# Will this change to a Trainium2 kernel pass its check?

The kernel runs 3 model parts in a row (fnetl, yuan, dsdec) on the 8 cores of one Trainium2 chip. It is written with Tile and Bass and kept as a source tree under src/, which a build step joins into one file. The check builds it, runs it in the instruction-level simulator with the race detector on, and compares the outputs with a reference. The source before the change passes.

## The change

~~~diff
--- a/src/dsdec/loads.py
+++ b/src/dsdec/loads.py
@@ -13,13 +13,11 @@
     return out
 def latent(kit, place, name):
     return Load(place, kit.arena[place], kit.arena[place][:], kit.ins[name][:, :, :].rearrange("(k p) h e -> p k (h e)", k=KC))
-def early(kit):
+def plan(kit):
     a, ins, out = kit.arena, kit.ins, angles(kit)
     out += [latent(kit, "WUK", "dsdec_w_uk"), latent(kit, "WUV", "dsdec_w_uv")]
     out += layout.load(kit, "WQ3", "dsdec_w_q") + layout.load(kit, "WKV", "dsdec_w_kv")
-    return out + [Load("GCR", a["GCR"], a["GCR"][:, :], ins["dsdec_g_c"][:].unsqueeze(0).to_broadcast([3, 512]))]
-def plan(kit):
-    a, ins, out = kit.arena, kit.ins, sequence(kit, 2)
+    out.append(Load("GCR", a["GCR"], a["GCR"][:, :], ins["dsdec_g_c"][:].unsqueeze(0).to_broadcast([3, 512])))
     src = ins["dsdec_w_o"]
     out += [Load("WO3", a["WO3"], a["WO3"][:, h, :], src[128 * h : 128 * h + 128, :]) for h in range(2)]
     out += layout.paired(layout.load(kit, "WG3", "dsdec_w_gate", 4), layout.load(kit, "WU3", "dsdec_w_up", 4))
--- a/src/dsdec/stage_cache.py
+++ b/src/dsdec/stage_cache.py
@@ -21,10 +21,10 @@
         if fed and n == FED_AFTER:
             kit.stream.feed(**fed, after=(pe, pe.n))
         left.append((line, line.tick(copy(dst, out))))
-def turn(kit, b, fill=0):
+def turn(kit, b, fill=0, **fed):
     a, pe, act, dve = kit.arena, kit.pe, kit.act, kit.dve
     with kit.section(f"dsdec_turn{b}") as s:
-        turn_tiles(kit, (4, 7, 5, 6), sequence_jobs(kit, b))
+        turn_tiles(kit, (4, 7, 5, 6), sequence_jobs(kit, b), **fed)
         if fill:
             kit.fill(s, 3, fill)
         s.last()
--- a/src/fnetl/stage_norm.py
+++ b/src/fnetl/stage_norm.py
@@ -24,6 +24,7 @@
         for m in range(KD):
             ins = nc.tensor.transpose(rows[:, 128 * m : 128 * m + 128], a["Y0T"][:, m, :], a["CB"][:, :128])
         pe.hold(nc.scalar, pe.tick(ins))
+        kit.stream.feed(until="ROT0", after=(pe, pe.n))
         act.tick(nc.scalar.copy(a["Y0R"][:ROWS, :], rows))
         kit.fill(s, 4, 26)
         s.ends(act, a["Y0R"])
--- a/src/schedule.py
+++ b/src/schedule.py
@@ -21,8 +21,8 @@
 def run(tc, ins, outs):
     kit = Kit(tc, ins, outs)
     kit.stream.plan(
-        fnetl_loads.plan(kit), yuan_loads.plan(kit), dsdec_loads.sequence(kit, 1), dsdec_loads.sequence(kit, 0),
-        yuan_loads.gate_up(kit, 1), dsdec_loads.early(kit), yuan_loads.down(kit), dsdec_loads.plan(kit),
+        fnetl_loads.plan(kit), yuan_loads.plan(kit), *(dsdec_loads.sequence(kit, b) for b in (1, 0, 2)),
+        yuan_loads.gate_up(kit, 1), yuan_loads.down(kit), dsdec_loads.plan(kit),
     )
     fnetl(kit)
     yuan(kit)
@@ -32,9 +32,9 @@
     return (gather(flat(kit.arena[f"{name}{part}"]), kit.arena[f"IN{part}"][:]) for part in range(2))
 def scatter_parts(kit):
     return (scatter(kit.arena[f"OUT{part}"][:], kit.arena[f"SUM{part}"][:]) for part in range(2))
-def store(kit, out, rows):
-    for _ in kit.exchange.on_root([mybir.EngineType.SP]):
-        kit.nc.sync.dma_start(out, rows)
+def store(kit, engine, out, rows):
+    for _ in kit.exchange.on_root([engine.engine]):
+        engine.dma_start(out, rows)
 def fnetl(kit):
     a, exchange = kit.arena, kit.exchange
     stage_rows.run(kit, kit.nc.scalar.partition_id())
@@ -53,10 +53,12 @@
         stage_cache.turn(kit, 1, fill=10)
         yuan_norm.run(kit)
         exchange.start(*halves(kit, "H2T"), gather(a["LNR"][:, 80:120], a["RATE"][:]))
-        stage_cache.turn(kit, 0)
+        stage_cache.turn(kit, 0, until="ROT2")
         exchange.arrive(block=True)
     yuan_ffn.first(kit)
     yuan_ffn.run(kit)
+    send(to_root(a["Y0R"][:80, :], a["Y0G"][:], lambda r: a["Y0G"][:, r, :]))
+    store(kit, kit.nc.gpsimd, kit.outs[0][:, :].rearrange("(r p) f -> p r f", r=8), a["Y0G"][:])
     last_rows = [gather(flat(a[f"P24{part}"]), a[f"GX{part}"][:]) for part in range(2)]
     rows = [scatter(a[f"OUT{part}"][:], a[f"IN{part}"][:]) for part in range(2)]
     send(*(x for pair in zip(last_rows, rows) for x in pair))
@@ -72,14 +74,14 @@
     send(*(scatter_rows(a["CTX"][32 * b : 32 * b + 16, :], a["GC"][8 * b : 8 * b + 8]) for b in range(3)))
     stage_finish.run(kit, 1)
     stage_out.run(kit)
-    y0, y1 = a["Y0G"], a["Y1G"]
-    rows = [to_root(a["Y0R"][:80, :], y0[:], lambda r: y0[:, r, :])]
-    rows += [to_root(a[f"Y1R{h}"][:40, :], y1[:, :, h], lambda r, h=h: y1[:, r, h, :]) for h in range(2)]
-    send(gather(flat(a["OS"]), a["GO"][:]), *rows)
-    store(kit, kit.outs[0][:, :].rearrange("(r p) f -> p r f", r=8), y0[:])
-    store(kit, kit.outs[1][:, :].rearrange("(r p) (h f) -> p r h f", r=8, h=2), y1[:])
-    dsdec_ffn.run(kit)
-    send(*(to_root(flat(a[f"FS{part}"]), a[f"IN{part}"][:], lambda r, part=part: a[f"IN{part}"][:, r, 0:192]) for part in range(2)))
+    y1 = a["Y1G"]
+    rows = [to_root(a[f"Y1R{h}"][:40, :], y1[:, :, h], lambda r, h=h: y1[:, r, h, :]) for h in range(2)]
+    sums = [to_root(flat(a[f"FS{h}"]), a[f"IN{h}"][:], lambda r, h=h: a[f"IN{h}"][:, r, 0:192]) for h in range(2)]
+    with kit.exchange.over(a["GO"], *(part.dst for part in rows + sums)):
+        send(gather(flat(a["OS"]), a["GO"][:]), *rows)
+        store(kit, nc.sync, kit.outs[1][:, :].rearrange("(r p) (h f) -> p r h f", r=8, h=2), y1[:])
+        dsdec_ffn.run(kit)
+        send(*sums)
     dsdec_finish.run(kit)
     for part in range(2):
         cols = slice(1024 * part, 1024 * part + 1024)
--- a/src/yuan/attend.py
+++ b/src/yuan/attend.py
@@ -76,7 +76,6 @@
         return self.kit.pe.tick(ins)
 def run(kit, s, output):
     nc, a, pe, act, dve = kit.nc, kit.arena, kit.pe, kit.act, kit.dve
-    kit.stream.feed(until="ROT0", after=(kit.pool, kit.pool.tick(nc.gpsimd.nop())))
     p, heads = Projection(kit, s), [Head(kit, 0), Head(kit, 1)]
     for j in range(4):
         p.raw(j)
@@ -128,7 +127,6 @@
     turned = heads[1].turned_leave(full, dve, nc.vector)
     pe.hold(nc.scalar, mixed)
     act.hold(nc.tensor, act.tick(nc.scalar.copy(a["MIX"][:, 0, :], a.bank(MIXED[0], T))))
-    kit.stream.hold(nc.tensor, "WO")
     for m in range(AHEAD // 2):
         output(0, m)
     dve.hold(nc.tensor, turned)
--- a/src/yuan/stage_ffn.py
+++ b/src/yuan/stage_ffn.py
@@ -38,7 +38,9 @@
         kit.stream.feed(until="WO3", after=(kit.pool, kit.pool.tick(nc.gpsimd.nop())))
         for m in range(AHEAD, 4):
             products(kit, m, 0)
-            products(kit, m, 1)
+            ins = products(kit, m, 1)
+        pe.hold(nc.gpsimd, pe.tick(ins))
+        kit.pool.tick(nc.gpsimd.nop())
         for quarter in (2, 3):
             kit.stream.hold(nc.tensor, f"GATE1:{quarter - 2}", f"UP1:{quarter - 2}")
             for m in range(4 if quarter == 2 else 1):
~~~

## Review

The change moves one stream feed and adds another, moves a store and puts it on gpsimd, and adds an exchange.over block. Which files does src/ hold?

~~~text
$ wc -l src/*
    1 src/NAME
  206 src/build.py
   33 src/common/arena.py
   60 src/common/constants.py
   24 src/common/evacuate.py
   72 src/common/exchange.py
   13 src/common/fold.py
   25 src/common/kit.py
   14 src/common/layout.py
   13 src/common/lines.py
   47 src/common/norm.py
  157 src/common/plan.py
   32 src/common/section.py
   50 src/common/stream.py
   24 src/dsdec/config.py
   28 src/dsdec/loads.py
   42 src/dsdec/new_token.py
   22 src/dsdec/small_norm.py
  116 src/dsdec/stage_attend.py
   56 src/dsdec/stage_cache.py
   19 src/dsdec/stage_enter.py
   65 src/dsdec/stage_ffn.py
   24 src/dsdec/stage_finish.py
   31 src/dsdec/stage_out.py
   50 src/dsdec/stage_queries.py
   13 src/fnetl/config.py
   66 src/fnetl/dft.py
   17 src/fnetl/loads.py
   98 src/fnetl/stage_ffn.py
   34 src/fnetl/stage_norm.py
   31 src/fnetl/stage_rows.py
    5 src/main.py
   86 src/schedule.py
  138 src/yuan/attend.py
   20 src/yuan/config.py
   24 src/yuan/enter.py
   22 src/yuan/loads.py
   40 src/yuan/prepare.py
   79 src/yuan/project.py
   23 src/yuan/stage_attention.py
   95 src/yuan/stage_ffn.py
   25 src/yuan/stage_finish.py
   40 src/yuan/stage_norm.py
 2080 total
~~~

The listing shows 43 files, 42 of them Python, with the stream, exchange and placement plan under src/common. How does src/common/stream.py order its loads, its feed limits and its waits?

~~~text
$ cat -n src/common/stream.py | sed -n '1,50p'
1	from collections import namedtuple
2	RING = 12
3	Load = namedtuple("Load", "key target dst src")
4	Ticket = namedtuple("Ticket", "section sem value")
5	def kilobytes(load):
6	    return load.dst.free_nbytes() / 1024
7	class Stream:
8	    def __init__(self, tc):
9	        self.nc = tc.nc
10	        self.sems = [tc.alloc_semaphore(f"stream_{i}") for i in range(RING)]
11	        self.counts = [0] * RING
12	        self.turn = 0
13	        self.section = None
14	        self.pending, self.tickets = [], {}
15	        self.side, self.side_count = tc.alloc_semaphore("stream_side"), 0
16	    def enter(self, section):
17	        self.section, self.counts, self.side_count = section, [0] * RING, 0
18	    def plan(self, *lists):
19	        for loads in lists:
20	            self.pending += loads
21	    def feed(self, size=None, *, until=None, after=None):
22	        if after:
23	            after[0].hold(self.nc.sync, after[1])
24	        if until:
25	            size = sum(map(kilobytes, self.pending[: 1 + max(i for i, x in enumerate(self.pending) if x.key == until)]))
26	        while self.pending and size >= kilobytes(self.pending[0]) - 0.01:
27	            load = self.pending.pop(0)
28	            size -= kilobytes(load)
29	            self.start(load)
30	    def aside(self, engine, loads):
31	        for load in loads:
32	            engine.dma_start(load.dst, load.src).then_inc(self.side, 16)
33	        self.side_count += 16 * len(loads)
34	        for load in loads:
35	            self.section.at(self.side, self.side_count, (load.target,))
36	            self.tickets[load.key] = [Ticket(self.section, self.side, self.side_count)]
37	    def start(self, load):
38	        engine = self.nc.sync
39	        i = self.turn % RING
40	        self.turn += 1
41	        if self.counts[i]:
42	            engine.wait_ge(self.sems[i], self.counts[i])
43	        engine.dma_start(load.dst, load.src).then_inc(self.sems[i], 16)
44	        self.counts[i] += 16
45	        self.section.at(self.sems[i], self.counts[i], (load.target,))
46	        self.tickets.setdefault(load.key, []).append(Ticket(self.section, self.sems[i], self.counts[i]))
47	    def hold(self, engine, *keys):
48	        for ticket in (t for key in keys for t in self.tickets[key]):
49	            if ticket.section is self.section:
50	                engine.wait_ge(ticket.sem, ticket.value)
~~~

The listing shows src/schedule.py with 86 lines. In what order do the stages, exchanges and stores run before the change?

~~~text
$ cat -n src/schedule.py | sed -n '1,80p'
1	from concourse import mybir
2	from src.common.exchange import gather, scatter, scatter_rows, scatter_tokens, to_root
3	from src.common.kit import Kit
4	from src.dsdec import config as dsdec_config
5	from src.dsdec import loads as dsdec_loads
6	from src.dsdec import stage_attend, stage_cache, stage_enter, stage_out, stage_queries
7	from src.dsdec import stage_ffn as dsdec_ffn
8	from src.dsdec import stage_finish as dsdec_finish
9	from src.fnetl import config as fnetl_config
10	from src.fnetl import loads as fnetl_loads
11	from src.fnetl import stage_ffn, stage_norm, stage_rows
12	from src.yuan import config as yuan_config
13	from src.yuan import loads as yuan_loads
14	from src.yuan import prepare, stage_attention, stage_finish
15	from src.yuan import stage_ffn as yuan_ffn
16	from src.yuan import stage_norm as yuan_norm
17	def spec():
18	    return {**fnetl_config.SPEC, **yuan_config.SPEC, **dsdec_config.SPEC}
19	def flat(t):
20	    return t[:].rearrange("p m t -> p (m t)")
21	def run(tc, ins, outs):
22	    kit = Kit(tc, ins, outs)
23	    kit.stream.plan(
24	        fnetl_loads.plan(kit), yuan_loads.plan(kit), dsdec_loads.sequence(kit, 1), dsdec_loads.sequence(kit, 0),
25	        yuan_loads.gate_up(kit, 1), dsdec_loads.early(kit), yuan_loads.down(kit), dsdec_loads.plan(kit),
26	    )
27	    fnetl(kit)
28	    yuan(kit)
29	    dsdec(kit)
30	    assert not kit.stream.pending, kit.stream.pending[0].key
31	def halves(kit, name):
32	    return (gather(flat(kit.arena[f"{name}{part}"]), kit.arena[f"IN{part}"][:]) for part in range(2))
33	def scatter_parts(kit):
34	    return (scatter(kit.arena[f"OUT{part}"][:], kit.arena[f"SUM{part}"][:]) for part in range(2))
35	def store(kit, out, rows):
36	    for _ in kit.exchange.on_root([mybir.EngineType.SP]):
37	        kit.nc.sync.dma_start(out, rows)
38	def fnetl(kit):
39	    a, exchange = kit.arena, kit.exchange
40	    stage_rows.run(kit, kit.nc.scalar.partition_id())
41	    exchange.send(*halves(kit, "X1B"))
42	    stage_ffn.run(kit)
43	    with exchange.over(*a.get("SUM0", "SUM1", "GZ", "RATEZ")):
44	        exchange.send(*scatter_parts(kit))
45	        prepare.turn_angles(kit, (4, 5))
46	        stage_norm.run(kit)
47	        exchange.send(gather(flat(a["ZR"]), a["GZ"][:]), gather(a["LNZ"][:, 40:80], a["RATEZ"][:]))
48	def yuan(kit):
49	    a, exchange, send = kit.arena, kit.exchange, kit.exchange.send
50	    with exchange.over(*a.get("SUM0", "SUM1", "IN0", "IN1", "RATE")):
51	        stage_attention.run(kit)
52	        send(*scatter_parts(kit))
53	        stage_cache.turn(kit, 1, fill=10)
54	        yuan_norm.run(kit)
55	        exchange.start(*halves(kit, "H2T"), gather(a["LNR"][:, 80:120], a["RATE"][:]))
56	        stage_cache.turn(kit, 0)
57	        exchange.arrive(block=True)
58	    yuan_ffn.first(kit)
59	    yuan_ffn.run(kit)
60	    last_rows = [gather(flat(a[f"P24{part}"]), a[f"GX{part}"][:]) for part in range(2)]
61	    rows = [scatter(a[f"OUT{part}"][:], a[f"IN{part}"][:]) for part in range(2)]
62	    send(*(x for pair in zip(last_rows, rows) for x in pair))
63	def dsdec(kit):
64	    nc, a, send = kit.nc, kit.arena, kit.exchange.send
65	    stage_cache.run(kit)
66	    stage_enter.run(kit)
67	    stage_queries.run(kit)
68	    send(scatter_tokens(a["QS"][:], a["GQ"][:]))
69	    stage_finish.run(kit, 0)
70	    kit.tc.no_sync_barrier()
71	    stage_attend.run(kit)
72	    send(*(scatter_rows(a["CTX"][32 * b : 32 * b + 16, :], a["GC"][8 * b : 8 * b + 8]) for b in range(3)))
73	    stage_finish.run(kit, 1)
74	    stage_out.run(kit)
75	    y0, y1 = a["Y0G"], a["Y1G"]
76	    rows = [to_root(a["Y0R"][:80, :], y0[:], lambda r: y0[:, r, :])]
77	    rows += [to_root(a[f"Y1R{h}"][:40, :], y1[:, :, h], lambda r, h=h: y1[:, r, h, :]) for h in range(2)]
78	    send(gather(flat(a["OS"]), a["GO"][:]), *rows)
79	    store(kit, kit.outs[0][:, :].rearrange("(r p) f -> p r f", r=8), y0[:])
80	    store(kit, kit.outs[1][:, :].rearrange("(r p) (h f) -> p r h f", r=8, h=2), y1[:])
~~~

The listing shows src/common/plan.py with 157 lines. Where are the tiles placed, and which of them share bytes?

~~~text
$ cat -n src/common/plan.py | sed -n '1,80p'
1	from concourse import mybir
2	bf, f32 = mybir.dt.bfloat16, mybir.dt.float32
3	REGIONS = {
4	    "K": 7552,
5	    "A": 44032,
6	    "B": 32768,
7	    "C": 24576,
8	    "D": 16384,
9	    "F": 27648,
10	    "H": 12288,
11	    "OUT": 10240,
12	    "IN": 10240,
13	    "W1": 2560,
14	    "W2": 6144,
15	    "W6": 4864,
16	    "W7": 1280,
17	    "W8": 1280,
18	    "W9": 1664,
19	    "W11": 4096,
20	    "W12": 768,
21	    "W13": 2304,
22	}
23	PLACES = {
24	    "CB": ("K", 0, (128, 640), bf),
25	    "ONES_B": ("K", 1280, (128, 128), bf),
26	    "IDF": ("K", 1536, (128, 128), f32),
27	    "VECB": ("K", 2048, (128, 108), bf),
28	    "YGA": ("K", 2272, (128, 16), f32),
29	    "EPS": ("K", 2336, (128, 1), f32),
30	    "TURN3": ("K", 2368, (128, 2), bf),
31	    "COS2": ("K", 2400, (128, 320), bf),
32	    "SIN2": ("K", 3040, (128, 320), bf),
33	    "M3": ("K", 3680, (128, 128), bf),
34	    "STAT": ("K", 4064, (128, 64), f32),
35	    "LNR": ("K", 4320, (128, 160), f32),
36	    "GCR": ("K", 4960, (3, 512), bf),
37	    "QP": ("K", 5984, (128, 5, 3, 32), bf),
38	    "MASK": ("K", 7488, (128, 1), f32),
39	    "ZERO": ("K", 6976, (128, 256), bf),
40	    "X": ("A", 0, (128, 5, 1024), bf),
41	    "CD": ("A", 10240, (128, 8, 1024), bf),
42	    "SD": ("A", 26624, (128, 8, 1024), bf),
43	    "CT": ("C", 0, (128, 2, 640), bf),
44	    "X1R": ("C", 0, (128, 8, 80), f32),
45	    "CTT": ("C", 2560, (128, 5, 160), bf),
46	    "PT": ("C", 4160, (128, 8, 2, 80), bf),
47	    "XO": ("C", 6720, (128, 1024), bf),
48	    "TABF": ("C", 8768, (128, 512), f32),
49	    "VECR": ("C", 10816, (128, 128), bf),
50	    "CSN": ("C", 11584, (80, 2, 4, 64), bf),
51	    "Y0R": ("W11", 2048, (128, 1024), bf),
52	    "H1": ("C", 15360, (128, 4, 640), bf),
53	    "WU1": ("D", 0, (128, 8, 512), bf),
54	    "WD1": ("D", 8192, (128, 4, 1024), bf),
55	    "FOLD": ("H", 0, (128, 4, 256), bf),
56	    "VS": ("W1", 0, (128, 8, 80), f32),
57	    "CV": ("W2", 0, (128, 8, 80), f32),
58	    "SQ": ("W2", 2560, (128, 8, 80), bf),
59	    "X1B0": ("W2", 3840, (128, 4, 80), bf),
60	    "X1B1": ("W2", 4480, (128, 4, 80), bf),
61	    "VB": ("W7", 0, (128, 8, 80), bf),
62	    "Y0T": ("W8", 0, (128, 8, 80), bf),
63	    "Y0G": ("D", 0, (80, 8, 1024), bf),
64	    "SUM0": ("H", 2048, (128, 8, 320), bf),
65	    "SUM1": ("H", 7168, (128, 8, 320), bf),
66	    "OUT0": ("OUT", 0, (128, 8, 320), bf),
67	    "OUT1": ("OUT", 5120, (128, 8, 320), bf),
68	    "IN0": ("IN", 0, (128, 8, 320), bf),
69	    "IN1": ("IN", 5120, (128, 8, 320), bf),
70	    "GATE0": ("A", 0, (128, 8, 688), bf),
71	    "UP0": ("A", 11008, (128, 8, 688), bf),
72	    "GATE1": ("A", 22016, (128, 8, 688), bf),
73	    "UP1": ("A", 33024, (128, 8, 688), bf),
74	    "WQ": ("B", 0, (128, 16, 256), bf),
75	    "WK": ("B", 8192, (128, 16, 256), bf),
76	    "WV": ("B", 16384, (128, 16, 256), bf),
77	    "WO": ("B", 24576, (128, 2, 2048), bf),
78	    "WDN": ("C", 0, (128, 6, 2048), bf),
79	    "ZR": ("W12", 0, (128, 8, 40), bf),
80	    "LNZ": ("K", 4960, (128, 80), f32),
~~~

The first 80 lines of plan.py put Y0G at D 0 and WDN at C 0; stream.py shows that the planned loads queue on nc.sync in list order. Which other tiles share D, IN, K and W11?

~~~text
$ cat -n src/common/plan.py | sed -n '80,157p'
80	    "LNZ": ("K", 4960, (128, 80), f32),
81	    "RATEZ": ("W9", 0, (128, 8, 40), f32),
82	    "CRS": ("W1", 0, (128, 2, 320), f32),
83	    "GZ": ("C", 2560, (128, 8, 320), bf),
84	    "GZC": ("C", 7680, (128, 8, 320), bf),
85	    "PTT": ("D", 0, (128, 2, 3, 320), bf),
86	    "V": ("D", 3840, (128, 3, 256), bf),
87	    "P": ("D", 5376, (128, 2, 3, 320), bf),
88	    "QK": ("D", 9216, (128, 4, 320), bf),
89	    "AB": ("D", 11776, (128, 2, 2, 320), bf),
90	    "MIX": ("D", 14336, (128, 2, 320), bf),
91	    "X2": ("W1", 0, (128, 16, 40), f32),
92	    "GT": ("W2", 0, (128, 2, 2, 320), bf),
93	    "RATE": ("W7", 0, (128, 8, 40), f32),
94	    "SQ2": ("W2", 2560, (128, 16, 40), bf),
95	    "H2T0": ("W2", 3840, (128, 8, 40), bf),
96	    "H2T1": ("W2", 4480, (128, 8, 40), bf),
97	    "HID": ("W6", 0, (128, 6, 320), bf),
98	    "SG": ("W9", 0, (128, 2, 320), bf),
99	    "Y1T0": ("W8", 0, (128, 8, 40), bf),
100	    "Y1T1": ("W8", 640, (128, 8, 40), bf),
101	    "Y1G": ("B", 0, (40, 8, 2, 1024), bf),
102	    "Y1R0": ("W11", 0, (128, 1024), bf),
103	    "Y1R1": ("OUT", 8192, (128, 1024), bf),
104	    "XM": ("W11", 0, (128, 16, 24), bf),
105	    "P240": ("W7", 0, (128, 8, 24), bf),
106	    "P241": ("W7", 384, (128, 8, 24), bf),
107	    "WG3": ("A", 0, (128, 16, 684), bf),
108	    "WU3": ("A", 21888, (128, 16, 684), bf),
109	    "LATT0": ("B", 0, (128, 4, 1024), bf),
110	    "LATT1": ("B", 8192, (128, 4, 1024), bf),
111	    "LATT2": ("B", 16384, (128, 4, 1024), bf),
112	    "ROTT0": ("B", 24576, (128, 1024), bf),
113	    "ROTT1": ("B", 26624, (128, 1024), bf),
114	    "ROTT2": ("B", 28672, (128, 1024), bf),
115	    "WQ3": ("D", 0, (128, 16, 384), bf),
116	    "WKV": ("D", 12288, (128, 16, 72), bf),
117	    "LAT0": ("F", 0, (128, 8, 512), bf),
118	    "LAT1": ("F", 8192, (128, 8, 512), bf),
119	    "LAT2": ("F", 16384, (128, 8, 512), bf),
120	    "ROT0": ("F", 24576, (128, 8, 64), bf),
121	    "ROT1": ("F", 25600, (128, 8, 64), bf),
122	    "ROT2": ("F", 26624, (128, 8, 64), bf),
123	    "WUK": ("H", 0, (128, 4, 256), bf),
124	    "WUV": ("H", 2048, (128, 4, 256), bf),
125	    "WUKT": ("B", 30720, (128, 2, 512), bf),
126	    "WO3": ("H", 4096, (128, 2, 2048), bf),
127	    "GX0": ("W2", 0, (128, 8, 192), bf),
128	    "GX1": ("W2", 3072, (128, 8, 192), bf),
129	    "X3T": ("W12", 0, (128, 16, 24), bf),
130	    "GO": ("OUT", 0, (128, 8, 384), bf),
131	    "X4": ("W1", 0, (128, 16, 24), f32),
132	    "DR": ("W2", 0, (128, 576), f32),
133	    "SQ3": ("W2", 2560, (128, 16, 24), bf),
134	    "H3T": ("W2", 3840, (128, 16, 24), bf),
135	    "PR": ("W6", 0, (128, 1040), bf),
136	    "PRT": ("W6", 2080, (128, 9, 96), bf),
137	    "CTX": ("W6", 3808, (128, 512), bf),
138	    "OS": ("W7", 0, (128, 16, 24), bf),
139	    "Y2T": ("W8", 0, (128, 16, 24), bf),
140	    "SG3": ("W9", 0, (128, 6, 24), bf),
141	    "GT3": ("W2", 0, (128, 2, 6, 24), f32),
142	    "FS0": ("W9", 576, (128, 8, 24), bf),
143	    "FS1": ("W9", 960, (128, 8, 24), bf),
144	    "HID3": ("W9", 1344, (128, 6, 24), bf),
145	    "Y2R0": ("W11", 0, (128, 1024), bf),
146	    "Y2R1": ("W11", 2048, (128, 1024), bf),
147	    "QS": ("OUT", 0, (24, 1224), bf),
148	    "GQ": ("OUT", 2464, (24, 1224), bf),
149	    "KT": ("W13", 0, (128, 3), bf),
150	    "GC": ("OUT", 6144, (24, 2, 512), bf),
151	    "GCT": ("W13", 1152, (128, 2, 4, 24), bf),
152	    "QB": ("W13", 1920, (128, 4, 24), bf),
153	    "MX3": ("W13", 2112, (128, 2, 24), bf),
154	    "LNT": ("W13", 2208, (128, 5, 3), bf),
155	    "PD": ("W13", 2240, (128, 3), bf),
156	    "LNB": ("W13", 64, (3, 512), bf),
157	}
~~~

The listing shows src/dsdec/loads.py with 28 lines. In what order do the loads stand, and with which keys?

~~~text
$ cat -n src/dsdec/loads.py | sed -n '1,28p'
1	from src.common import layout
2	from src.common.stream import Load
3	from src.dsdec.config import HID, KC, TILES
4	def sequence(kit, b):
5	    a, ins = kit.arena, kit.ins
6	    whole = ins["dsdec_lat_past"][b].rearrange("(p t) c -> p t c", t=TILES)
7	    out = [Load(f"LAT{b}", a[f"LAT{b}"], a[f"LAT{b}"][:, t : t + 4], whole[:, t : t + 4]) for t in (0, 4)]
8	    return out + [Load(f"ROT{b}", a[f"ROT{b}"], a[f"ROT{b}"][:], ins["dsdec_rot_past"][b].rearrange("(p t) c -> p t c", t=TILES))]
9	def angles(kit):
10	    t, out = kit.arena["TURN3"], []
11	    for c, name in enumerate(("dsdec_cos", "dsdec_sin")):
12	        out += [Load("TURN3", t, t[32 * h : 32 * h + 32, c : c + 1], kit.ins[name][:, :].rearrange("o e -> e o")) for h in range(2)]
13	    return out
14	def latent(kit, place, name):
15	    return Load(place, kit.arena[place], kit.arena[place][:], kit.ins[name][:, :, :].rearrange("(k p) h e -> p k (h e)", k=KC))
16	def early(kit):
17	    a, ins, out = kit.arena, kit.ins, angles(kit)
18	    out += [latent(kit, "WUK", "dsdec_w_uk"), latent(kit, "WUV", "dsdec_w_uv")]
19	    out += layout.load(kit, "WQ3", "dsdec_w_q") + layout.load(kit, "WKV", "dsdec_w_kv")
20	    return out + [Load("GCR", a["GCR"], a["GCR"][:, :], ins["dsdec_g_c"][:].unsqueeze(0).to_broadcast([3, 512]))]
21	def plan(kit):
22	    a, ins, out = kit.arena, kit.ins, sequence(kit, 2)
23	    src = ins["dsdec_w_o"]
24	    out += [Load("WO3", a["WO3"], a["WO3"][:, h, :], src[128 * h : 128 * h + 128, :]) for h in range(2)]
25	    out += layout.paired(layout.load(kit, "WG3", "dsdec_w_gate", 4), layout.load(kit, "WU3", "dsdec_w_up", 4))
26	    wd, src = a["WDN"], ins["dsdec_w_down"]
27	    out += [Load("WD3", wd, wd[:, k, :], src[128 * k : 128 * k + 128, :]) for k in range(5)]
28	    return out + [Load("WD3", wd, wd[: HID - 640, 5, :], src[640:HID, :])]
~~~

stream.py shows that feed takes a size or a key and that hold waits only inside one section. Where in src are feed and stream.hold used?

~~~text
$ grep -rnE 'feed\(|stream\.|FED|fed\b' src
src/schedule.py:23:    kit.stream.plan(
src/schedule.py:30:    assert not kit.stream.pending, kit.stream.pending[0].key
src/common/section.py:10:        self.kit.stream.enter(self)
src/common/stream.py:21:    def feed(self, size=None, *, until=None, after=None):
src/common/constants.py:42:    kit.stream.aside(engine, loads + extra)
src/common/constants.py:44:    nc, dve, a, hold = kit.nc, kit.dve, kit.arena, kit.stream.hold
src/common/constants.py:53:    kit.stream.hold(nc.tensor, "VECR")
src/fnetl/stage_rows.py:14:        kit.stream.feed(until="WU1:1")
src/fnetl/stage_ffn.py:50:    kit.stream.hold(nc.tensor, "WD1:0", "WD1:1")
src/fnetl/stage_ffn.py:86:        kit.stream.feed(until="CSN", after=(pe, 3))
src/fnetl/dft.py:7:    nc, a, pe, act, dve, hold = kit.nc, kit.arena, kit.pe, kit.act, kit.dve, kit.stream.hold
src/dsdec/stage_cache.py:6:FED_AFTER = 4
src/dsdec/stage_cache.py:7:def turn_tiles(kit, banks, jobs, **fed):
src/dsdec/stage_cache.py:21:        if fed and n == FED_AFTER:
src/dsdec/stage_cache.py:22:            kit.stream.feed(**fed, after=(pe, pe.n))
src/yuan/stage_ffn.py:38:        kit.stream.feed(until="WO3", after=(kit.pool, kit.pool.tick(nc.gpsimd.nop())))
src/yuan/stage_ffn.py:43:            kit.stream.hold(nc.tensor, f"GATE1:{quarter - 2}", f"UP1:{quarter - 2}")
src/yuan/stage_ffn.py:68:        kit.stream.feed(10.8, after=(pe, full))
src/yuan/stage_ffn.py:89:        kit.stream.hold(nc.tensor, "WDN")
src/yuan/stage_finish.py:11:            kit.stream.feed(until="WD3", after=(kit.pool, sent))
src/yuan/prepare.py:15:                kit.stream.hold(nc.scalar, place)
src/yuan/prepare.py:26:        kit.stream.feed(13.6, after=(pe, pe.n))
src/yuan/attend.py:79:    kit.stream.feed(until="ROT0", after=(kit.pool, kit.pool.tick(nc.gpsimd.nop())))
src/yuan/attend.py:131:    kit.stream.hold(nc.tensor, "WO")
~~~

plan.py puts Y0G at D 0 with 16384 bytes and WQ3 and WKV in the same D; yuan/stage_ffn.py line 38 feeds through WO3 before the new Y0G send. Where does src/dsdec/stage_queries.py read WQ3 and WKV?

~~~text
$ cat -n src/dsdec/stage_queries.py | sed -n '1,50p'
1	from concourse import mybir
2	from src.common import norm
3	from src.dsdec import small_norm
4	from src.dsdec.config import B, DOWN, HEAD_ROW, KD, LATENT, SCALE
5	MULT = mybir.AluOpType.mult
6	def run(kit):
7	    nc, a, pe, act, dve = kit.nc, kit.arena, kit.pe, kit.act, kit.dve
8	    with kit.section("dsdec_queries") as s:
9	        x3, h = a["X3T"][:], a["H3T"]
10	        scaled = small_norm.scaled(kit, s, x3, "dsdec_g_a")
11	        dve.hold(nc.tensor, scaled)
12	        heads = a.bank(0, 4 * B).rearrange("p (j t) -> p j t", j=4)
13	        for j, (first, count) in enumerate(((0, 128), (192, 128), (128, 64), (320, 64))):
14	            for k in range(KD):
15	                w = a["WQ3"][:, k, first : first + count]
16	                ins = nc.tensor.matmul(heads[:count, j, :], w, h[:, k, :], start=k == 0, stop=k == KD - 1)
17	            if j == 0:
18	                known, rate = small_norm.rate(kit, x3, a.bank(7, B))
19	                known_rows, rate_rows = small_norm.rate_of_rows(kit, a.bank(6, 1, rows=B))
20	        pe.hold(nc.vector, pe.tick(ins))
21	        act.hold(nc.vector, known)
22	        nc.vector.tensor_tensor(a["QB"][:, 0:2, :], heads[:, 0:2, :], norm.over(rate, 2), MULT)
23	        raw = dve.tick(nc.vector.tensor_tensor(a["QB"][:64, 2:4, :], heads[:64, 2:4, :], norm.over(rate[:64], 2), MULT))
24	        down = a.bank(1, DOWN, rows=B)
25	        for k in range(KD):
26	            ins = nc.tensor.matmul(down, h[:, k, :], a["WKV"][:, k, :], start=k == 0, stop=k == KD - 1)
27	        pe.hold(nc.scalar, pe.tick(ins))
28	        act.hold(nc.scalar, known_rows)
29	        row = a["QS"]
30	        act.tick(nc.scalar.mul(row[:, 2 * HEAD_ROW :], down, rate_rows))
31	        dve.hold(nc.tensor, raw)
32	        for head in range(2):
33	            latent = a.bank(2 + head, LATENT, rows=B)
34	            ins = nc.tensor.matmul(latent, a["QB"][:, head, :], a["WUKT"][:, head, :], start=True, stop=True)
35	            line, engine = (dve, nc.vector) if head else (act, nc.scalar)
36	            scaled = nc.vector.tensor_scalar_mul if head else nc.scalar.mul
37	            pe.hold(engine, pe.tick(ins))
38	            line.tick(scaled(row[:, HEAD_ROW * head : HEAD_ROW * head + LATENT], latent, SCALE))
39	        turned = a.bank(4, 128, rows=B).rearrange("p (h e) -> p h e", h=2)
40	        for head in range(2):
41	            ins = nc.tensor.matmul(turned[:, head, :], a["QB"][:64, 2 + head, :], a["M3"][:64, 0:64], start=True, stop=True)
42	        pe.hold(nc.scalar, pe.tick(ins))
43	        act.tick(nc.scalar.mul(row[:, : 2 * HEAD_ROW].rearrange("p (h c) -> p h c", h=2)[:, :, LATENT:], turned, SCALE))
44	        s.ends(act, row)
45	        s.ends(dve, row)
46	        s.last()
47	        s.ends(pe, *a.get("SQ3", "ONES_B", "H3T", "WQ3", "WKV", "WUKT", "QB", "M3"))
48	        s.ends(act, *a.get("X3T", "SQ3", "LNR", "EPS", "STAT"))
49	        s.ends(dve, *a.get("X3T", "H3T", "LNR", "VECB", "QB"))
50	        s.ends_all(pe, act, dve)
~~~

The order of the loads in the middle of the list depends on src/yuan/loads.py. Which tiles do its plan, gate_up and down lists fill?

~~~text
$ cat -n src/yuan/loads.py | sed -n '1,22p'
1	from src.common import layout
2	from src.common.stream import Load
3	from src.yuan.config import HID
4	def angles(kit):
5	    csn = kit.arena["CSN"]
6	    return [
7	        Load("CSN", csn, csn[:, c], kit.ins[name][:, :].rearrange("(i p) e -> p i e", i=4))
8	        for c, name in enumerate(("yuan_cos", "yuan_sin"))
9	    ]
10	def plan(kit):
11	    out = []
12	    for place, name in (("WK", "yuan_w_k"), ("WQ", "yuan_w_q"), ("WV", "yuan_w_v")):
13	        out += layout.load(kit, place, name)
14	    out += angles(kit) + layout.load(kit, "WO", "yuan_w_o")
15	    return out + gate_up(kit, 0)
16	def gate_up(kit, half):
17	    gate, up = (layout.load(kit, f"{place}{half}", name, 2, 8 * half) for place, name in (("GATE", "yuan_w_gate"), ("UP", "yuan_w_up")))
18	    return layout.paired(gate, up)
19	def down(kit):
20	    wd, src = kit.arena["WDN"], kit.ins["yuan_w_down"]
21	    out = [Load("WDN", wd, wd[:, k, :], src[128 * k : 128 * k + 128, :]) for k in range(5)]
22	    return out + [Load("WDN", wd, wd[at : at + HID - 640, 5, :], src[640:HID, :]) for at in (0, 64)]
~~~

stage_queries.py lines 16 and 26 read WQ3 and WKV. Do library files hold a check of a read against the tensor that last wrote its bytes, under the words for aliases or for a last write?

~~~text
$ grep -rnE '(last|since|been) (written|wrote)|was written (by|as|through|under)|read.*(of|from) (bytes|memory).*(tensor|alias)|StaleRead|ClobberedRead|check_uninitialized_reads' lib/concourse
(library or docs, not printed)
~~~

The grep pointed to lib/concourse/bass_interp_rust.pyi lines 453 to 465 and 1131 to 1170, where a read check against the tensor that last wrote the bytes is declared, on by default. What exactly does it refuse?

~~~text
$ cat -n lib/concourse/bass_interp_rust.pyi | sed -n '445,490p'
(library or docs, not printed)
~~~

The stub lines showed a check, on by default and switched off where a run does not test its data, that raises when a read meets unwritten bytes or bytes last written through another tensor; they did not say whether a remote write counts in it. Still open is the lost WO wait: WO is 8192 bytes by plan.py line 77, ahead of GATE0. In which section does the 13.6 feed of src/yuan/prepare.py start it?

~~~text
$ cat -n src/yuan/prepare.py | sed -n '1,40p'
1	from concourse import mybir
2	from src.common.constants import vec
3	from src.yuan.config import KZ
4	ALU = mybir.AluOpType
5	RING = 4
6	class FoldHalves:
7	    def __init__(self, kit, places):
8	        self.kit, self.todo, self.added = kit, [(place, k) for place in places for k in range(KZ)], []
9	    def steps(self, count):
10	        kit, nc = self.kit, self.kit.nc
11	        for _ in range(min(count, len(self.todo))):
12	            (place, k), n = self.todo.pop(0), len(self.added)
13	            w, high = kit.arena[place], kit.arena["FOLD"][:, n % RING, :]
14	            if k == 0:
15	                kit.stream.hold(nc.scalar, place)
16	            if n >= RING:
17	                kit.dve.hold(nc.scalar, self.added[n - RING])
18	            scale = kit.arena["YGA"][:, k + KZ : k + KZ + 1]
19	            kit.act.hold(nc.vector, kit.act.tick(nc.scalar.mul(high, w[:, k + KZ, :], scale)))
20	            gain = vec(kit, "yuan_g_a")[:, k : k + 1]
21	            self.added.append(kit.dve.tick(nc.vector.scalar_tensor_tensor(w[:, k, :], w[:, k, :], gain, high, ALU.mult, ALU.add)))
22	def turn_angles(kit, banks):
23	    nc, a, pe, dve = kit.nc, kit.arena, kit.pe, kit.dve
24	    with kit.section("yuan_angles") as s:
25	        kit.fill(s, 7, 33)
26	        kit.stream.feed(13.6, after=(pe, pe.n))
27	        turned = []
28	        for c, bank in enumerate(banks):
29	            out = a.bank(bank, 320)
30	            for i in range(4):
31	                for half in (slice(0, 64), slice(64, 128)):
32	                    ins = nc.tensor.matmul(out[half, 80 * i : 80 * i + 80], a["CSN"][:, c, i, :], a["CB"][:80, :80], start=True, stop=True)
33	            turned.append((out, pe.tick(ins)))
34	        for (out, count), place in zip(turned, a.get("COS2", "SIN2")):
35	            pe.hold(nc.vector, count)
36	            dve.tick(nc.vector.tensor_copy(place[:], out))
37	        s.last()
38	        s.ends(pe, *a.get("CSN", "CB"))
39	        s.ends(dve, *a.get("COS2", "SIN2"))
40	        s.ends_all(pe, dve)
~~~

prepare.py lines 24 to 26 feed 13.6 kilobytes, more than WO's 8, in the section yuan_angles, so likely no wait for WO is lost. The hazard that weighs most is Y0G written over WQ3 and WKV in D. Does the check on the changed kernel report that read?

## Verdict

1. The change moves the Y0R send into Y0G, and its store, from behind stage_out to directly behind yuan_ffn.run, moves the feed until ROT0 earlier and adds a feed until ROT2.
2. Main hazard: plan.py lines 63, 115 and 116 put Y0G at D 0 (8 x 1024 x 2 = 16384 bytes), WQ3 at D 0 (16 x 384 x 2 = 12288) and WKV at D 12288. In the new list WQ3 and WKV stand ahead of WO3, so the feed until WO3 (yuan/stage_ffn.py line 38) loads both before the send. No later load refills them: dsdec/loads.py holds their one load.
3. Before, stage_queries (lines 16 and 26) read WQ3 and WKV ahead of the send. Now the send overwrites both on the root first.
4. The simulator by default demands bytes last written through the tensor read (bass_interp_rust.pyi lines 461 to 464), so the root's WQ3 matmul should stop the run. That remote writes count there is likely, not read.
5. WO: the 13.6 kilobyte feed in yuan_angles covers its 8, in an earlier section, where hold adds no wait. That point is closed.
6. LAT and ROT have region F alone; GATE0 and UP0 share A with X, CD and SD, whose last readers were not read. That point is open.

Forecast: bad read.

## The check

~~~text
tile_stack_fnetl_yuan_dsdec.py: 41 modules, 1917 lines
E   concourse.bass_interp.WorkerFailure: Worker process crashed during simulation: 1 (exit code 1)
E   Worker 1 raised RuntimeError: Attempt to read data for sbuf tensor timed_kernel/WQ3_121 (id: 34) accessed memory that's potentially conflicting with
E     - timed_kernel/Y0G_2273 (debug: Some(OpDebugInfo(OpDebugInfoData { op_name: None, tensorizer_id: None, filename: Some("tile_stack_fnetl_yuan_dsdec.py"), lineno: Some(260), bass_funcname: Some("common_arena__Arena.__getitem__"), kernel_name: Some("test_tile_stack_fnetl_yuan_dsdec:timed_kernel"), 
E    [len(self.mem_ids) = 139]
E   caused by RuntimeError: in instruction I-2586: OpDebugInfo(OpDebugInfoData { op_name: None, tensorizer_id: None, filename: Some("tile_stack_fnetl_yuan_dsdec.py"), lineno: Some(876), bass_funcname: Some("dsdec_stage_queries__run"), kernel_name: Some("test_tile_stack_fnetl_yuan_dsdec:timed_kernel"), 
1 failed
~~~

## Finding the cause

The run answered the last question: stage_queries read WQ3 bytes last written through Y0G. A free place for Y0G is needed; WDN fills C by plan.py line 78. Until when does src/yuan/stage_ffn.py read WDN?

~~~text
$ cat -n src/yuan/stage_ffn.py | sed -n '64,95p'
64	            if m == len(FT) - 1:
65	                nc.vector.tensor_tensor(a["HID"][64 : 64 + count, m, :], gated, scaled[:, 1, :], MULT)
66	            made.append(dve.tick(nc.vector.tensor_tensor(a["HID"][:count, m, :], gated, scaled[:, 1, :], MULT)))
67	        s.ends(act, a["GT"])
68	        s.ends(dve, *a.get("GT", "RATE"))
69	        s.ends(pe, *a.get("IN0", "IN1", "GATE0", "UP0", "GATE1", "UP1"))
70	        kit.stream.feed(10.8, after=(pe, full))
71	        nc.scalar.preload_act_table_set(norm.TABLES)
72	        def product(blocks, outs):
73	            for m, out in zip(blocks, outs):
74	                for k in range(len(FT) - 1):
75	                    if m == 0:
76	                        dve.hold(nc.tensor, made[k])
77	                    nc.tensor.matmul(out, a["WDN"][:, k, cols(m)], a["HID"][:, k, :], start=k == 0, stop=False)
78	            if blocks[0] == 0:
79	                dve.hold(nc.tensor, made[-1])
80	            return [
81	                nc.tensor.matmul(out, a["WDN"][half, len(FT) - 1, cols(m)], a["HID"][half, len(FT) - 1, :], start=False, stop=True)
82	                for half, m, out in zip((slice(0, SHORT), slice(64, 64 + SHORT)), blocks, outs)
83	            ]
84	        def last_rows(part):
85	            act.hold(nc.vector)
86	            dve.chain()
87	            late = a[f"OUT{part}"][:, 7, :].rearrange("p (m t) -> p m t", m=8)[:, :, LATE:]
88	            dve.tick(nc.vector.tensor_tensor(a[f"P24{part}"][:], late, a["XM"][:, 8 * part : 8 * part + 8, :], mybir.AluOpType.add))
89	            s.ends(dve, a[f"P24{part}"])
90	        dve.hold(nc.tensor, made[2])
91	        kit.stream.hold(nc.tensor, "WDN")
92	        evacuate.by_receiver(kit, s, KD, (4, 5, 6, 7, 0, 1, 2, 3), product, per_part=8, tokens=ROWS, after_part=last_rows)
93	        s.last()
94	        s.ends(pe, *a.get("HID", "WDN"))
95	        s.ends(act, a["SG"])
~~~

The listing shows WDN read at lines 77 and 81, and its use ended at line 94. stage_finish.py line 11 feeds through WD3, which dsdec/loads.py aims at WDN. In which section, and after what, does that feed stand?

~~~text
$ cat -n src/yuan/stage_finish.py | sed -n '1,25p'
1	from concourse import mybir
2	from src.common import fold
3	from src.yuan.config import KZ, ROWS
4	ADD = mybir.AluOpType.add
5	def run(kit, part):
6	    nc, a, pe, act, dve = kit.nc, kit.arena, kit.pe, kit.act, kit.dve
7	    with kit.section(f"yuan_finish{part}") as s:
8	        y, rows_out = a[f"Y1T{part}"], a[f"Y1R{part}"]
9	        if part == 0:
10	            sent = kit.pool.tick(nc.gpsimd.nop())
11	            kit.stream.feed(until="WD3", after=(kit.pool, sent))
12	        pe.hold(nc.vector, fold.receive(kit, s, part, part, first=True, place="IN"))
13	        bank = a.bank(part, 320).rearrange("p (m t) -> p m t", m=KZ)
14	        n = dve.tick(nc.vector.tensor_tensor(y[:], bank, a["X2"][:, KZ * part : KZ * part + KZ, :], ADD))
15	        dve.hold(nc.tensor, n)
16	        rows = a.bank(2 + part, 1024, rows=ROWS, dtype=mybir.dt.bfloat16)
17	        for j in range(KZ):
18	            ins = nc.tensor.transpose(rows[:, 128 * j : 128 * j + 128], y[:, j, :], a["CB"][:, :128])
19	        pe.hold(nc.scalar, pe.tick(ins))
20	        act.tick(nc.scalar.copy(rows_out[:ROWS, :], rows))
21	        s.ends(act, rows_out)
22	        s.last()
23	        s.ends(pe, y, a["CB"])
24	        s.ends(dve, y, a["X2"])
25	        s.ends_all(pe, act, dve)
~~~

stage_finish.py lines 9 to 11 load WD3 in the section yuan_finish0, and yuan/stage_ffn.py lines 77 to 94 hold the reads of WDN in yuan_ffn. Which other lines of src name WDN, WD3 or a tile of C?

~~~text
$ grep -rnE 'WDN|WD3|\("C"|"(CT|X1R|CTT|PT|XO|TABF|VECR|CSN|H1|GZ|GZC)"' src
src/schedule.py:43:    with exchange.over(*a.get("SUM0", "SUM1", "GZ", "RATEZ")):
src/schedule.py:47:        exchange.send(gather(flat(a["ZR"]), a["GZ"][:]), gather(a["LNZ"][:, 40:80], a["RATEZ"][:]))
src/common/constants.py:37:    return Load("IDF", a["IDF"], a["IDF"][:], table[:, 0:128]), Load("TABF", a["TABF"], a["TABF"][:], table[:, 128:640])
src/common/constants.py:39:    ins, rows, loads = kit.ins, kit.arena["VECR"], []
src/common/constants.py:41:        loads.append(Load("VECR", rows, rows[at : at + blocks, :], ins[name][:].rearrange("(r w) -> r w", w=128)))
src/common/constants.py:53:    kit.stream.hold(nc.tensor, "VECR")
src/common/constants.py:55:    pe.hold(nc.vector, pe.tick(nc.tensor.transpose(turned, a["VECR"][:ROWS, :], a["CB"][:ROWS, :ROWS])))
src/common/constants.py:60:    kit.dve.tick(kit.nc.vector.tensor_copy(kit.arena["CB"][:, 128:640], kit.arena["TABF"][:]))
src/common/plan.py:43:    "CT": ("C", 0, (128, 2, 640), bf),
src/common/plan.py:44:    "X1R": ("C", 0, (128, 8, 80), f32),
src/common/plan.py:45:    "CTT": ("C", 2560, (128, 5, 160), bf),
src/common/plan.py:46:    "PT": ("C", 4160, (128, 8, 2, 80), bf),
src/common/plan.py:47:    "XO": ("C", 6720, (128, 1024), bf),
src/common/plan.py:48:    "TABF": ("C", 8768, (128, 512), f32),
src/common/plan.py:49:    "VECR": ("C", 10816, (128, 128), bf),
src/common/plan.py:50:    "CSN": ("C", 11584, (80, 2, 4, 64), bf),
src/common/plan.py:52:    "H1": ("C", 15360, (128, 4, 640), bf),
src/common/plan.py:78:    "WDN": ("C", 0, (128, 6, 2048), bf),
src/common/plan.py:83:    "GZ": ("C", 2560, (128, 8, 320), bf),
src/common/plan.py:84:    "GZC": ("C", 7680, (128, 8, 320), bf),
src/fnetl/stage_rows.py:13:        constants.start_vectors(kit, nc.scalar, [Load("XO", a["XO"], a["XO"][:ROWS, :], own), mask])
src/fnetl/stage_rows.py:28:        s.ends(pe, *a.get("CB", "CT", "CTT", "X", "XO", "CD", "SD", "PT", "VECR", "VB", "SQ", "ONES_B"))
src/fnetl/stage_rows.py:29:        s.ends(act, *a.get("PT", "VB", "VS", "CV", "SQ", "LNR", "EPS"))
src/fnetl/stage_rows.py:30:        s.ends(dve, *a.get("IDF", "CB", "VECB", "YGA", "ONES_B", "EPS", "ZERO", "CTT", "PT", "VB", "VS", "CV", "LNR"))
src/fnetl/stage_ffn.py:15:    pool.tick(nc.gpsimd.tensor_tensor(a["X1R"][:], a["CV"][:], rate, ALU.mult))
src/fnetl/stage_ffn.py:17:    pool.tick(nc.gpsimd.tensor_tensor(a["X1R"][:], a["X1R"][:], norm.along(both, ROWS), ALU.add))
src/fnetl/stage_ffn.py:44:                    ins = nc.scalar.activation(a["H1"][:, m, HALF * h : HALF * h + HALF], a.bank(2 * m + h, HALF), GELU, bias=bias[:, m : m + 1])
src/fnetl/stage_ffn.py:61:                    a.bank(bank, HALF), a["WD1"][:, k, cols(m)], a["H1"][:, k, HALF * h : HALF * h + HALF],
src/fnetl/stage_ffn.py:80:        s.ends(pool, a["X1R"])
src/fnetl/stage_ffn.py:83:        s.ends(dve, *a.get("TABF", "CB"))
src/fnetl/stage_ffn.py:86:        kit.stream.feed(until="CSN", after=(pe, 3))
src/fnetl/stage_ffn.py:96:        s.ends(pe, *a.get("H1", "WD1", "VECB"))
src/fnetl/stage_ffn.py:97:        s.ends(act, *a.get("H1", "STAT", "WK", "WQ", "WV", "FOLD", "YGA"))
src/fnetl/dft.py:8:    ident, ctt, pt = a["CB"], a["CTT"], a["PT"]
src/fnetl/dft.py:15:            ins = nc.tensor.transpose(turned[:, at : at + 80], a["CT"][:80, c, 128 * i : 128 * i + 128], ident[:80, :80])
src/fnetl/dft.py:47:    hold(nc.tensor, "XO")
src/fnetl/dft.py:50:            value(m), a["XO"][:80, cols(m)], ident[:80, :80], start=m % 4 == 0, stop=False, skip_group_check=True
src/fnetl/loads.py:7:    out = [identity] + [Load(f"CT{c}", a["CT"], a["CT"][:80, c, :], ins[name][:, :]) for c, name in enumerate(("fnetl_cos_t", "fnetl_sin_t"))]
src/fnetl/stage_norm.py:9:        residual = [a["X1R"][:, 4 * h : 4 * h + 4, :].rearrange("p m t -> p (m t)") for h in range(2)]
src/fnetl/stage_norm.py:32:        s.ends(pe, *a.get("CB", "IDF", "X1R", "VB", "SQ", "SQ2", "ONES_B", "Y0T"))
(63 lines in all)
~~~

The listings showed WDN read in yuan/stage_ffn.py at lines 77 and 81, ended at line 94, and refilled with WD3 in yuan_finish0; C 0 to 16384 is free between them. Does Y0G at C 0 let the kernel pass?

The message names a read of WQ3 in dsdec_stage_queries__run that meets bytes of Y0G. plan.py lines 63, 115 and 116 put Y0G over WQ3 and WKV in D. yuan/stage_ffn.py line 38 feeds through WO3, so WQ3 and WKV are loaded during yuan_ffn. The lines that the change adds to schedule.py behind yuan_ffn.run then send Y0R into the root's Y0G, and stage_queries.py line 16 reads WQ3 afterwards. Before the change this send followed stage_out, when WQ3 was dead. In C, WDN holds the yuan down weights until yuan_ffn ends, and stage_finish.py line 11 loads WD3 into blocks 0 to 3 (4 x 4096 = 16384 bytes) and beyond only in yuan_finish0, behind the store in program order.

~~~diff
--- a/src/common/plan.py
+++ b/src/common/plan.py
@@ -60,7 +60,7 @@
     "X1B1": ("W2", 4480, (128, 4, 80), bf),
     "VB": ("W7", 0, (128, 8, 80), bf),
     "Y0T": ("W8", 0, (128, 8, 80), bf),
-    "Y0G": ("D", 0, (80, 8, 1024), bf),
+    "Y0G": ("C", 0, (80, 8, 1024), bf),
     "SUM0": ("H", 2048, (128, 8, 320), bf),
     "SUM1": ("H", 7168, (128, 8, 320), bf),
     "OUT0": ("OUT", 0, (128, 8, 320), bf),
~~~

The read error on WQ3 should be gone, because WQ3 and WKV keep D to themselves after their load. Tile should order the Y0G writes behind the WDN reads and the WD3 load behind the store. The kernel likely passes; the barriers of the moved sends are the remaining doubt.

~~~text
tile_stack_fnetl_yuan_dsdec.py: 41 modules, 1917 lines
Relative error of output 0 in the simulator: 2.731e-03
Relative error of output 1 in the simulator: 6.042e-03
Relative error of output 2 in the simulator: 7.212e-03
1 passed
~~~

## Why

In src/common/plan.py, Y0G lay at D 0 over WQ3 and WKV. The feed through WO3 in src/yuan/stage_ffn.py loads both. The change moved the send into Y0G from behind stage_out to directly behind yuan_ffn.run, so on the root it came between that load and the matmuls of src/dsdec/stage_queries.py. The failing run stopped there in worker 1, naming a read of WQ3 that conflicted with Y0G; it did not name WKV. Moving Y0G alone to C 0 made the check pass.

To carry away: across these versions, the send into Y0G failed when it stood in program order between the load of WQ3 and WKV on its bytes and their reads, and held in D behind those reads and in C between yuan_ffn's reads of WDN and the WD3 load.

Read before the verdict: src/common/stream.py:1-50, src/schedule.py:1-80, src/common/plan.py:1-80, src/common/plan.py:80-157, src/dsdec/loads.py:1-28, src/dsdec/stage_queries.py:1-50, src/yuan/loads.py:1-22, lib/concourse/bass_interp_rust.pyi:445-490, src/yuan/prepare.py:1-40.
